# Will this change to a Trainium2 kernel pass its check?

The kernel runs 4 model parts in a row (aimv2, gmlpb, mamba370, rnnt) on the 8 cores of one Trainium2 chip. It is written with Tile and Bass and kept as a source tree under src/, which a build step joins into one file. The check builds it, runs it in the instruction-level simulator with the race detector on, and compares the outputs with a reference. The source before the change passes.

## The change

~~~diff
--- a/src/aimv2/back.py
+++ b/src/aimv2/back.py
@@ -1,8 +1,10 @@
 from src.aimv2.config import DIM, HID, K
 from src.aimv2.weights import WIDE
 from src.common.env import ACT, ALU, BF16, F32
+from src.common.filler import Filler
 from src.common.section import Section, flips, product
 from src.common.tokens import AB, OWN
+from src.common.warm import warm
 HEAD = ((0, AB), (AB, OWN))
 class Project:
     def __init__(self, env):
@@ -11,7 +13,7 @@
         self.h2 = env.kept["a.h2"] = [env.tile("a.h2", [128, OWN], BF16) for _ in range(K)]
         self.rstd = env.tile("a.rstd", [128, OWN], F32)
         self.sqs = [env.tile("a.sq", [128, OWN], BF16) for _ in range(3)]
-    def part(self, sec, part, gate=None):
+    def part(self, sec, part, late, gate=None):
         env, w, mix, xo, ones, eps = self.env, self.env["a.wo"], self.env[f"a.mixr{part}"], self.env["a.xoT"], self.env["c.ones"], self.env["c.eps"]
         lo, hi = HEAD[part]
         own, x1, rstd, sqs, cell, g = slice(lo, hi), self.x1, self.rstd, self.sqs, sec.cell, env["a.vec"]["g_m"]
@@ -29,21 +31,26 @@
                 total(j - 2)
             sec.do("dve", [cps, cell(xo)], [cx1[j]], "tensor_tensor", out=x1[:, j, own], in0=ps[:, own], in1=xo[:, j, own], op=ALU.add)
             sec.do("act", [cx1[j]], [csq[j % 3]], "activation", out=sqs[j % 3][:, own], in_=x1[:, j, own], func=ACT.Square)
+            for step in late.take(1):
+                step()
         total(K - 2)
         total(K - 1)
         sec.do("act", [css, cell(eps)], [crstd], "activation", out=rstd[:, own], in_=ss, func=ACT.Ln, scale=1.0 / DIM, bias=eps[:, 0:1])
         sec.do("act", [], [crstd], "activation", out=rstd[:, own], in_=rstd[:, own], func=ACT.Exp, scale=-0.5)
-        if part:
-            sec.engine("act").preload_act_table(ACT.Silu)
-        for j in range(K):
+        def normed(j):
             sec.do("dve", [cx1[j], crstd, cell(env["a.cols"])], [cell(self.h2[j])], "scalar_tensor_tensor", out=self.h2[j][:, own], in0=x1[:, j, own], scalar=g[:, j : j + 1], in1=rstd[:, own], op0=ALU.mult, op1=ALU.mult)
+        return [lambda j=j: normed(j) for j in range(K)]
 def project(env, gate, before):
     p = Project(env)
     with Section(env, "wo") as sec:
         for step in before:
             step(sec)
-        p.part(sec, 0)
-        p.part(sec, 1, gate)
+        late = p.part(sec, 0, Filler())
+        warm(env, sec, 4, 0)
+        last = p.part(sec, 1, Filler(late), gate)
+        sec.engine("act").preload_act_table(ACT.Silu)
+        for step in last:
+            step()
 def hidden(env, chunks, first, last, filler):
     h2 = env["a.h2"]
     hid = env.kept.setdefault("a.hid", []) or env["a.hid"]
--- a/src/aimv2/embed.py
+++ b/src/aimv2/embed.py
@@ -14,13 +14,12 @@
     nc, mine = env.nc, env["a.own"]
     xoT = env.keep("a.xoT", [128, K, tokens.OWN], BF16)
     steps = []
-    for b, (lo, hi) in enumerate(((0, tokens.AB), (tokens.AB, tokens.OWN))):
+    for lo, hi in ((0, tokens.AB), (tokens.AB, tokens.OWN)):
         n = hi - lo
         xo = env.tile("a.xo", [n, DIM], BF16)
         nc.sync.dma_start(out=xo[:], in_=mine[lo:hi, :])
-        def step(sec, b=b, lo=lo, hi=hi, n=n, xo=xo):
-            bank, ident = sec.bank(env.banks[b]), env["c.ident"]
-            tr = env.banks[b][:].bitcast(BF16)[:, 0 : K * n].rearrange("p (k t) -> p k t", k=K)
+        def step(sec, ps, bank, lo=lo, hi=hi, n=n, xo=xo):
+            ident, tr = env["c.ident"], ps.bitcast(BF16)[:, 0 : K * n].rearrange("p (k t) -> p k t", k=K)
             sec.pe([sec.cell(xo), sec.cell(ident)], [bank], flips([tr[:, k, :] for k in range(K)], [xo[:, 128 * k : 128 * (k + 1)] for k in range(K)], ident[0:n, 0:n]))
             sec.do("dve", [bank], [sec.cell(xoT)], "tensor_copy", out=xoT[:, :, lo:hi], in_=tr)
         steps.append(step)
--- a/src/aimv2/front.py
+++ b/src/aimv2/front.py
@@ -112,9 +112,10 @@
             self.scores(2)
             self.group(0, 2, t[0], self.ct[0], "dve")
             self.rounds(0, SPLIT, filler)
-    def emit_rest(self):
+    def emit_rest(self, own):
         with Section(self.env, "front2") as self.sec:
             Attend.cells(self, self.sec)
-            self.rounds(SPLIT, ROWS + 2, Filler())
+            flips = [lambda sec, n=n, step=step: step(sec, self.s[n][:, 0:FREE], self.cs[n]) for n, step in enumerate(own)]
+            self.rounds(SPLIT, ROWS + 2, Filler(flips))
 SPLIT = 8
 
--- a/src/mamba370/plan.py
+++ b/src/mamba370/plan.py
@@ -10,7 +10,8 @@
     Buf("m.wze", KJ * VAL * 2, "a.down", "m.ssm"),
     Buf("m.wue", KJ * UCOLS * 2, "a.down", "m.ssm"),
     Buf("m.wdte", KJ * OWN_HEADS * 2, "a.down", "m.ssm"),
-    Buf("m.wo", KO // 2 * DIM * 2, "g.pos", "r.rec", bufs=2),
+    Buf("m.wo0", KO // 2 * DIM * 2, "a.down", "r.rec"),
+    Buf("m.wo1", KO // 2 * DIM * 2, "g.pos", "r.rec"),
     Buf("m.cols", 64 * 4, "a.f0", "m.out"),
     Buf("m.cols.raw", 256, "a.f0", "a.f3"),
     Buf("m.conv", UT * TAPS * 256, "a.f2", "m.ssm"),
--- a/src/mamba370/weights.py
+++ b/src/mamba370/weights.py
@@ -36,7 +36,7 @@
     env.keep("m.conv", [128, UT, TAPS, 128], BF16)
 def load_out(env, half):
     n = KO // 2
-    w = env.tile("m.wo", [128, n, DIM], BF16)
+    w = env.tile(f"m.wo{half}", [128, n, DIM], BF16)
     env.stream.load(w, (w[:], tiles(env.ins["mamba370_w_o"][128 * n * half : 128 * n * (half + 1)])))
     env.kept.setdefault("m.wo", []).append(w)
 def diagonals(env):
--- a/src/schedule.py
+++ b/src/schedule.py
@@ -53,13 +53,13 @@
     attention.emit(Filler(permute))
     heads.send(env["a.mix0"][:])
     heads = embed.exchange(env, 1)
-    attention.emit_rest()
+    attention.emit_rest(own)
     loads.gate_up(env, 3, 0)
     loads.gate_up(env, 3, 1)
     heads.send(env["a.mix1"][:])
     env.whole_banks()
     arrived = Gate(env, "heads")
-    back.project(env, arrived, [env["a.vec"].step] + own)
+    back.project(env, arrived, [env["a.vec"].step])
     env.stream.hold(arrived)
     for c in (4, 5):
         loads.gate_up(env, c, 0)
@@ -78,6 +78,7 @@
     folds = Filler(mamba_weights.fold(env))
     for name in ("side", "main", "out"):
         gmlpb_weights.load(env, name)
+    mamba_weights.load_out(env, 0)
     back.down(env, 0, 2, folds)
     back.down(env, 2, 4, Filler())
     back.rows(env, 0, 0, 4, 0)
@@ -90,13 +91,10 @@
     mixed = outer.exchange(env, 0)
     inner.main_half(env)
     run_steps(env, "small", folds.rest() + mamba_weights.small(env), 18)
-    arrived = Gate(env, "side")
-    outer.mix(env, 0, arrived)
+    outer.mix(env, 0)
     mixed.send(env["g.mixed0"][:])
     mixed = outer.exchange(env, 1)
     outer.mix(env, 1)
-    env.stream.hold(arrived)
-    mamba_weights.load_out(env, 0)
     mixed.send(env["g.mixed1"][:])
     rows = enter.exchange(env)
     run_steps(env, "gain", mamba_weights.gain(env, 0), 9)
@@ -119,7 +117,7 @@
     gated.send(env["m.prod"][:].rearrange("p r f t -> p r (f t)"))
     emit.store(env)
     Store(env, 1).send([(env["g.y"][:], 0, ("grid", "tail", "b"))])
-    run_steps(env, "states", mamba_weights.gain(env, 1) + states + recur.opening(env), 5)
+    run_steps(env, "states", states + recur.opening(env) + mamba_weights.gain(env, 1), 3)
     leave.project(env)
     recur.run(env, Filler(leave.rest(env)))
     Store(env, 2).send([(env["m.y"][:], 0, ("grid", "tail"))])
~~~

## Review

The diff makes Project.part return the h2 steps and take a Filler named late, and it inserts warm between the two parts. This look at src/aimv2/back.py asks which banks, cells and gate waits surround the moved steps, and whether the delayed h2 steps still see tiles that part 1 leaves alone.

~~~text
$ cat -n src/aimv2/back.py | sed -n '1,75p'
1	from src.aimv2.config import DIM, HID, K
2	from src.aimv2.weights import WIDE
3	from src.common.env import ACT, ALU, BF16, F32
4	from src.common.section import Section, flips, product
5	from src.common.tokens import AB, OWN
6	HEAD = ((0, AB), (AB, OWN))
7	class Project:
8	    def __init__(self, env):
9	        self.env = env
10	        self.x1 = env.keep("a.x1", [128, K, OWN], F32)
11	        self.h2 = env.kept["a.h2"] = [env.tile("a.h2", [128, OWN], BF16) for _ in range(K)]
12	        self.rstd = env.tile("a.rstd", [128, OWN], F32)
13	        self.sqs = [env.tile("a.sq", [128, OWN], BF16) for _ in range(3)]
14	    def part(self, sec, part, gate=None):
15	        env, w, mix, xo, ones, eps = self.env, self.env["a.wo"], self.env[f"a.mixr{part}"], self.env["a.xoT"], self.env["c.ones"], self.env["c.eps"]
16	        lo, hi = HEAD[part]
17	        own, x1, rstd, sqs, cell, g = slice(lo, hi), self.x1, self.rstd, self.sqs, sec.cell, env["a.vec"]["g_m"]
18	        crstd, cx1, csq = sec.part(rstd), sec.parts(x1, K), [cell(t) for t in sqs]
19	        banks = [(env.banks[b], sec.bank(env.banks[b])) for b in range(4, 8)]
20	        ss, css = banks[3][0][:, own], banks[3][1]
21	        def total(j):
22	            sec.pe([cell(ones), csq[j % 3]], [css], [("matmul", (ss,), dict(lhsT=ones[:], rhs=sqs[j % 3][:, own], start=j == 0, stop=j == K - 1))])
23	        for j in range(K):
24	            ps, cps = banks[j % 3]
25	            sec.pe([cell(w), cell(mix)], [cps], product(ps[:, own], [(w[:, k, 128 * j : 128 * (j + 1)], mix[:, k, :]) for k in range(K)]))
26	            if j == 0 and gate:
27	                gate.open(sec, "pe")
28	            if j > 1:
29	                total(j - 2)
30	            sec.do("dve", [cps, cell(xo)], [cx1[j]], "tensor_tensor", out=x1[:, j, own], in0=ps[:, own], in1=xo[:, j, own], op=ALU.add)
31	            sec.do("act", [cx1[j]], [csq[j % 3]], "activation", out=sqs[j % 3][:, own], in_=x1[:, j, own], func=ACT.Square)
32	        total(K - 2)
33	        total(K - 1)
34	        sec.do("act", [css, cell(eps)], [crstd], "activation", out=rstd[:, own], in_=ss, func=ACT.Ln, scale=1.0 / DIM, bias=eps[:, 0:1])
35	        sec.do("act", [], [crstd], "activation", out=rstd[:, own], in_=rstd[:, own], func=ACT.Exp, scale=-0.5)
36	        if part:
37	            sec.engine("act").preload_act_table(ACT.Silu)
38	        for j in range(K):
39	            sec.do("dve", [cx1[j], crstd, cell(env["a.cols"])], [cell(self.h2[j])], "scalar_tensor_tensor", out=self.h2[j][:, own], in0=x1[:, j, own], scalar=g[:, j : j + 1], in1=rstd[:, own], op0=ALU.mult, op1=ALU.mult)
40	def project(env, gate, before):
41	    p = Project(env)
42	    with Section(env, "wo") as sec:
43	        for step in before:
44	            step(sec)
45	        p.part(sec, 0)
46	        p.part(sec, 1, gate)
47	def hidden(env, chunks, first, last, filler):
48	    h2 = env["a.h2"]
49	    hid = env.kept.setdefault("a.hid", []) or env["a.hid"]
50	    if first == 0:
51	        hid += [env.tile("a.hid", [128, OWN], BF16) for _ in range(HID)]
52	    acts = [env.tile("a.silu", [128, OWN], F32) for _ in range(3)]
53	    wide = WIDE
54	    with Section(env, f"ffn{first}") as sec:
55	        ch2, cact = [sec.cell(t) for t in h2], [sec.cell(t) for t in acts]
56	        banks = [(env.banks[b], sec.bank(env.banks[b])) for b in range(6)]
57	        for m in range(first, last):
58	            pair, at = [chunks[m * 128 // wide, n] for n in range(2)], m * 128 % wide
59	            cpair = [sec.cell(t) for t in pair]
60	            for n in range(2):
61	                ps, cps = banks[2 * (m % 3) + n]
62	                calls = product(ps[:, 0:OWN], [(pair[n][:, k, at : at + 128], h2[k][:]) for k in range(K)])
63	                if m == 0 and n == 0:
64	                    for k, call in enumerate(calls):
65	                        sec.pe([cpair[n], ch2[k]], [cps], [call])
66	                else:
67	                    sec.pe([cpair[n], *ch2], [cps], calls)
68	            (gate, cgate), (up, cup) = banks[2 * (m % 3)], banks[2 * (m % 3) + 1]
69	            sec.do("act", [cgate], [cact[m % 3]], "activation", out=acts[m % 3][:], in_=gate[:, 0:OWN], func=ACT.Silu)
70	            sec.do("dve", [cup, cact[m % 3]], [sec.cell(hid[m])], "tensor_tensor", out=hid[m][:], in0=up[:, 0:OWN], in1=acts[m % 3][:], op=ALU.mult)
71	            for step in filler.share(last - m):
72	                step(sec)
73	def down(env, first, last, filler):
74	    hid, ws, x1 = env["a.hid"], env["a.wdown"], env["a.x1"]
75	    if first == 0:
~~~

The back.py lines showed that each step uses the part and bank cells of its Section: crstd and cx1 come from sec.part and sec.parts, and each part asks again for banks 4 to 7 through sec.bank. The diff keeps old cells alive in closures. What do the Section methods named there do on a second request, and how are orders tracked?

~~~text
$ cat -n src/common/section.py | sed -n '1,80p'
1	LANES = 2
2	ENGINES = {"pe": "tensor", "act": "scalar", "dve": "vector", "pool": "gpsimd", "sp": "sync"}
3	class Cell:
4	    def __init__(self, tile, bank=False):
5	        self.tile, self.bank = tile, bank
6	        self.wrote = None
7	        self.readers = {}
8	class Section:
9	    def __init__(self, env, name):
10	        self.env, self.name = env, name
11	        env.sections += 1
12	        self.lane = env.sections % LANES
13	        self.eng, self.sem, self.count = {}, {}, {}
14	        self.seen = {}
15	        self.cells, self.whole = [], {}
16	        self.done = {}
17	    def engine(self, e):
18	        if e not in self.eng:
19	            self.eng[e] = getattr(self.env.nc, ENGINES[e])
20	            key = (e, self.lane)
21	            if key not in self.env.lanes:
22	                self.env.lanes[key] = self.env.tc.alloc_semaphore(f"steps_{e}{self.lane}")
23	            self.sem[e], self.count[e] = self.env.lanes[key], 0
24	        return self.eng[e]
25	    def __enter__(self):
26	        self.guard = self.env.tc.tile_critical(name=self.name, done=self.done)
27	        self.guard.__enter__()
28	        return self
29	    def __exit__(self, *error):
30	        if error[0] is None:
31	            last = {}
32	            for c in self.cells:
33	                for e, n in (*c.readers.items(), *([c.wrote] if c.wrote else [])):
34	                    key = (id(c.tile), e)
35	                    last[key] = (max(n, last.get(key, (0, None))[0]), c.tile)
36	            for e in self.eng:
37	                self.done.setdefault((self.sem[e], self.count[e]), [])
38	            for (_, e), (n, tile) in last.items():
39	                self.done.setdefault((self.sem[e], n), []).append(tile)
40	        return self.guard.__exit__(*error)
41	    def part(self, tile):
42	        self.cells.append(Cell(tile))
43	        return self.cells[-1]
44	    def parts(self, tile, n):
45	        return [self.part(tile) for _ in range(n)]
46	    def cell(self, tile):
47	        return self._one(tile, False)
48	    def bank(self, tile):
49	        return self._one(tile, True)
50	    def bank_part(self, tile):
51	        self.cells.append(Cell(tile, bank=True))
52	        return self.cells[-1]
53	    def _one(self, tile, bank):
54	        if id(tile) not in self.whole:
55	            self.cells.append(Cell(tile, bank))
56	            self.whole[id(tile)] = self.cells[-1]
57	        return self.whole[id(tile)]
58	    def _wait(self, e, other, count):
59	        if self.seen.get((e, other), 0) < count:
60	            self.eng[e].wait_ge(self.sem[other], count)
61	            self.seen[e, other] = count
62	    def _waits(self, e, reads, writes):
63	        need = {}
64	        for c in (*reads, *writes):
65	            if c.wrote and (c.wrote[0] != e or e != "pe"):
66	                need[c.wrote[0]] = max(need.get(c.wrote[0], 0), c.wrote[1])
67	        for c in (*writes, *(c for c in reads if c.bank)):
68	            for other, n in c.readers.items():
69	                if other != e:
70	                    need[other] = max(need.get(other, 0), n)
71	        for other, n in need.items():
72	            self._wait(e, other, n)
73	    def _note(self, e, reads, writes):
74	        self.count[e] += 1
75	        for c in reads:
76	            c.readers[e] = self.count[e]
77	        for c in writes:
78	            c.wrote, c.readers = (e, self.count[e]), {}
79	    def do(self, e, reads, writes, call, *more, **args):
80	        engine = self.engine(e)
~~~

Section showed that cell and bank return one Cell per tile per Section, while part and parts always create fresh Cells, so crstd of part 0 stays apart from that of part 1. The diff passes self.s, self.cs and FREE to the flips. Where are these, Filler, warm and whole_banks set, and who uses them?

~~~text
$ grep -rnE 'FREE|self\.cs\b|self\.s\b|class Filler|def warm|whole_banks|Attend\.cells|warm\(|def cells|SPLIT|self\.(cm|ct|ms)\b' src
src/aimv2/config.py:6:FREE = 512
src/aimv2/config.py:7:WIDTHS = [min(FREE, TOKENS - at) for at in range(0, TOKENS, FREE)]
src/aimv2/front.py:2:from src.aimv2.config import DIM, FREE, K, ROWS, SCALE, TOKENS, WIDTHS
src/aimv2/front.py:16:    def cells(self, sec):
src/aimv2/front.py:26:    def warm(self):
src/aimv2/front.py:28:        self.sec.pe([self.sec.cell(ones)], [self.ct[1]], [("matmul", (ps,), dict(lhsT=ones[:], rhs=ones[:], start=True, stop=True)) for _ in range(WARM)])
src/aimv2/front.py:39:        self.sec.pe([self.cxn[i % 3], self.cid], [self.ct[i % 2]], flips([tr[:, k, :] for k in range(K)], [xn[:, k::K] for k in range(K)], self.env["c.ident"][:]))
src/aimv2/front.py:42:        self.sec.do("dve", [self.ct[i % 2]], [self.ch[i]], "tensor_copy", out=self.h[:, :, 128 * i : 128 * (i + 1)], in_=tr)
src/aimv2/front.py:53:        at, n = FREE * g, WIDTHS[g]
src/aimv2/front.py:68:        s0, s1, t = self.s[0], self.s[1], self.t
src/aimv2/front.py:71:            third = lambda s, g: s[:, FREE * g : FREE * (g + 1)]
src/aimv2/front.py:72:            keys = [(third(s0, 0), self.cs[0]), (third(s0, 1), self.cs[0]), (third(s0, 2), self.cs2[0])]
src/aimv2/front.py:73:            queries = (third(s1, 0), self.cs[1])
src/aimv2/front.py:74:            values = [(third(s1, 1), self.cs[1]), (third(s1, 2), self.cs2[1]), (third(s1, 0), self.cs[1])]
src/aimv2/front.py:75:            self.warm()
src/aimv2/front.py:108:            self.group(0, 1, t[1], self.ct[1], "act")
src/aimv2/front.py:113:            self.group(0, 2, t[0], self.ct[0], "dve")
src/aimv2/front.py:114:            self.rounds(0, SPLIT, filler)
src/aimv2/front.py:117:            Attend.cells(self, self.sec)
src/aimv2/front.py:118:            self.rounds(SPLIT, ROWS + 2, Filler())
src/aimv2/front.py:119:SPLIT = 8
src/aimv2/attend.py:1:from src.aimv2.config import FREE, ROWS, TOKENS, WIDTHS
src/aimv2/attend.py:20:        self.s = [env.bank("a.s", [128, 3 * FREE], F32) for _ in range(2)]
src/aimv2/attend.py:21:        self.t = [env.bank("a.t6", [128, FREE], F32), env.bank("a.t7", [128, FREE], F32)]
src/aimv2/attend.py:22:    def cells(self, sec):
src/aimv2/attend.py:30:        self.cs, self.cs2 = [b(t) for t in self.s], [b(t) for t in self.s]
src/aimv2/attend.py:31:        self.ct = [b(t) for t in self.t]
src/aimv2/attend.py:36:        s, q = self.s[i % 2], self.q[:, 128 * i : 128 * (i + 1)]
src/aimv2/attend.py:37:        parts = [product(s[:, FREE * g : FREE * g + n], [(q, self.k[:, FREE * g : FREE * g + n])]) for g, n in enumerate(WIDTHS)]
src/aimv2/attend.py:38:        self.sec.pe([self.cq[i // 4], *self.ck], [self.cs[i % 2]], parts[0] + parts[1])
src/aimv2/attend.py:41:        self.sec.do("dve", [self.cs[i % 2], self.cs2[i % 2]], [self.cstat[0][i]], "tensor_reduce", out=self.stat[:, 0, i : i + 1], in_=self.s[i % 2][:, 0:TOKENS], axis=AXIS_X, op=ALU.max, negate=True)
src/aimv2/attend.py:43:        self.sec.do("act", [self.cs[i % 2], self.cs2[i % 2], self.cstat[0][i]], [self.cp[i % 3], self.cstat[1][i]], "activation",
src/aimv2/attend.py:44:                    out=self.p[i % 3][:], in_=self.s[i % 2][:, 0:TOKENS], func=ACT.Exp, bias=self.stat[:, 0, i : i + 1], accum_out=self.stat[:, 1, i : i + 1])
src/aimv2/attend.py:51:        self.sec.pe([self.cp[i % 3], self.cid], [self.ct[part]], flips([tr[:, b - lo, :] for b in range(lo, hi)], [p[:, 128 * b : 128 * (b + 1)] for b in range(lo, hi)], self.env["c.ident"][:]))
src/aimv2/attend.py:55:        self.copy(("dve", "act")[part], [self.ct[part]], [self.cpT[i % 2][part]], self.pT[i % 2][:, lo:hi, :], tr)
src/aimv2/attend.py:57:        out, pT = self.s[buf][:, SPARE], self.pT[i % 2]
src/aimv2/attend.py:60:        self.sec.do("dve", [self.cs2[buf], self.cstat[2][i]], [self.cmx[i % 2]], "tensor_scalar", out=self.mx[i % 2][:], in0=self.s[buf][:, SPARE], scalar1=self.stat[:, 2, i : i + 1], scalar2=None, op0=ALU.mult)
src/aimv2/attend.py:63:        self.sec.pe([self.cmx[i % 2], self.cid], [self.ct[0]], flips([out], [self.mx[i % 2][:]], self.env["c.ident"][:]))
src/aimv2/attend.py:66:        self.copy("dve", [self.ct[0]], [self.cmixT[i]], self.mixT[:, 128 * i : 128 * (i + 1)], ps)
src/schedule.py:60:    env.whole_banks()
(58 lines in all)
~~~

The grep showed self.s as two bank tiles of 3 * FREE in src/aimv2/attend.py with cells cs and cs2 made there; it printed 40 of 58 lines, so the definitions of Filler and warm stayed unseen. At what point of the rounds does rounds run a filler step, and which rows of s[0] and s[1] are in flight then?

~~~text
$ cat -n src/aimv2/attend.py | sed -n '20,99p'
20	        self.s = [env.bank("a.s", [128, 3 * FREE], F32) for _ in range(2)]
21	        self.t = [env.bank("a.t6", [128, FREE], F32), env.bank("a.t7", [128, FREE], F32)]
22	    def cells(self, sec):
23	        c, b = sec.part, sec.bank_part
24	        self.cq, self.ck = [c(self.q) for _ in WIDTHS], [c(self.k) for _ in WIDTHS]
25	        self.cv = [c(self.v) for _ in WIDTHS]
26	        self.cp, self.cpT = [c(t) for t in self.p], [(c(t), c(t)) for t in self.pT]
27	        self.cstat = [[c(self.stat) for _ in range(ROWS)] for _ in range(3)]
28	        self.cmx = [c(t) for t in self.mx]
29	        self.cmixT = [c(self.mixT) for _ in range(ROWS)]
30	        self.cs, self.cs2 = [b(t) for t in self.s], [b(t) for t in self.s]
31	        self.ct = [b(t) for t in self.t]
32	        self.cid = sec.cell(self.env["c.ident"])
33	    def copy(self, e, reads, writes, out, in_):
34	        self.sec.do(e, reads, writes, "copy" if e == "act" else "tensor_copy", out=out, in_=in_)
35	    def scores(self, i):
36	        s, q = self.s[i % 2], self.q[:, 128 * i : 128 * (i + 1)]
37	        parts = [product(s[:, FREE * g : FREE * g + n], [(q, self.k[:, FREE * g : FREE * g + n])]) for g, n in enumerate(WIDTHS)]
38	        self.sec.pe([self.cq[i // 4], *self.ck], [self.cs[i % 2]], parts[0] + parts[1])
39	        self.sec.pe([self.cq[i // 4], *self.ck], [self.cs2[i % 2]], parts[2])
40	    def top(self, i):
41	        self.sec.do("dve", [self.cs[i % 2], self.cs2[i % 2]], [self.cstat[0][i]], "tensor_reduce", out=self.stat[:, 0, i : i + 1], in_=self.s[i % 2][:, 0:TOKENS], axis=AXIS_X, op=ALU.max, negate=True)
42	    def exp(self, i):
43	        self.sec.do("act", [self.cs[i % 2], self.cs2[i % 2], self.cstat[0][i]], [self.cp[i % 3], self.cstat[1][i]], "activation",
44	                    out=self.p[i % 3][:], in_=self.s[i % 2][:, 0:TOKENS], func=ACT.Exp, bias=self.stat[:, 0, i : i + 1], accum_out=self.stat[:, 1, i : i + 1])
45	    def divide(self, i):
46	        self.sec.do("dve", [self.cstat[1][i]], [self.cstat[2][i]], "reciprocal", out=self.stat[:, 2, i : i + 1], in_=self.stat[:, 1, i : i + 1])
47	    def turn(self, i, part):
48	        lo, hi = PARTS[part]
49	        tr = self.t[part][:].bitcast(BF16)[:, 0 : 128 * (hi - lo)].rearrange("p (b t) -> p b t", b=hi - lo)
50	        p = self.p[i % 3]
51	        self.sec.pe([self.cp[i % 3], self.cid], [self.ct[part]], flips([tr[:, b - lo, :] for b in range(lo, hi)], [p[:, 128 * b : 128 * (b + 1)] for b in range(lo, hi)], self.env["c.ident"][:]))
52	    def turned(self, i, part):
53	        lo, hi = PARTS[part]
54	        tr = self.t[part][:].bitcast(BF16)[:, 0 : 128 * (hi - lo)].rearrange("p (b t) -> p b t", b=hi - lo)
55	        self.copy(("dve", "act")[part], [self.ct[part]], [self.cpT[i % 2][part]], self.pT[i % 2][:, lo:hi, :], tr)
56	    def mixed(self, i, buf):
57	        out, pT = self.s[buf][:, SPARE], self.pT[i % 2]
58	        self.sec.pe([*self.cv, *self.cpT[i % 2]], [self.cs2[buf]], product(out, [(pT[:, r, :], self.v[:, r, :]) for r in range(ROWS)]))
59	    def divided(self, i, buf):
60	        self.sec.do("dve", [self.cs2[buf], self.cstat[2][i]], [self.cmx[i % 2]], "tensor_scalar", out=self.mx[i % 2][:], in0=self.s[buf][:, SPARE], scalar1=self.stat[:, 2, i : i + 1], scalar2=None, op0=ALU.mult)
61	    def back(self, i):
62	        out = self.t[0][:].bitcast(BF16)[:, 896:1024]
63	        self.sec.pe([self.cmx[i % 2], self.cid], [self.ct[0]], flips([out], [self.mx[i % 2][:]], self.env["c.ident"][:]))
64	    def kept(self, i):
65	        ps = self.t[0][:].bitcast(BF16)[:, 896:1024]
66	        self.copy("dve", [self.ct[0]], [self.cmixT[i]], self.mixT[:, 128 * i : 128 * (i + 1)], ps)
67	        if i in SENT:
68	            first, part = SENT[i]
69	            at, n = 128 * first, 128 * (i + 1 - first)
70	            for out, src in tokens.spread(self.mix[part], self.mixT[:, at : at + n], at, n, (0, tokens.AB)[part]):
71	                self.copy("pool" if i == 3 else "dve", self.cmixT[first : i + 1], [self.sec.part(self.mix[part])], out, src)
72	    def rounds(self, first, last, filler):
73	        for i in range(first, last):
74	            old, new = 0 < i <= ROWS, i + 2 < ROWS
75	            if i < ROWS:
76	                self.turn(i, 0)
77	            if i > 1:
78	                self.back(i - 2)
79	            if i < ROWS:
80	                self.turn(i, 1)
81	            if old:
82	                self.mixed(i - 1, (i + 1) % 2)
83	            if new:
84	                self.top(i + 2)
85	            if old:
86	                self.divided(i - 1, (i + 1) % 2)
87	            if i < ROWS:
88	                self.turned(i, 0)
89	                self.turned(i, 1)
90	            if i > 1:
91	                self.kept(i - 2)
92	            if new:
93	                self.exp(i + 2)
94	            if i + 3 < ROWS:
95	                self.scores(i + 3)
96	            if i + 1 < ROWS:
97	                self.divide(i + 1)
98	            for step in filler.take(1):
99	                step(self.sec)
~~~

The rounds lines showed that the filler step runs last in each round, after exp(i + 2) where one is issued. emit_rest calls Attend.cells for section front2, which makes cs[0] and cs[1] afresh, so they do not carry the readers noted in section front to the flip. Open hazards: bytes of a.xo, a.xoT, a.h2, a.rstd and m.wo0, the xo DMA wait, the removed side gate, late order. Where does src/aimv2/plan.py place the a. tiles among these?

~~~text
$ grep -rnE 'Buf\(|"a\.down"|"a\.(f0|f1|f2|f3|wo)", "|STEPS|ORDER|PHASES' src/aimv2/plan.py
5:DOWN_FIRST = ("a.wo", "a.f0", "a.f0", "a.f0")
6:LAST = ("a.f0", "a.f1", "a.f1", "a.f2", "a.f3", "a.f3")
7:FIRST = ("a.embed", "a.embed", "a.embed", "a.attend", "a.wo", "a.wo")
9:    Buf("a.x", 2048, "a.embed", "a.embed", bufs=10),
10:    Buf("a.xn", 2048, "a.embed", "a.embed", bufs=3),
11:    Buf("a.junk", 2048, "a.embed", "a.embed"),
12:    Buf("a.ss1", ROWS * 4, "a.embed", "a.embed"),
13:    Buf("a.rstd1", ROWS * 4, "a.embed", "a.embed"),
14:    Buf("a.h", K * TOKENS * 2, "a.embed", "a.embed"),
15:    Buf("a.wqkv", K * 384 * 2, "a.embed", "a.embed"),
16:    Buf("a.q", TOKENS * 2, "a.embed", "a.attend"),
17:    Buf("a.k", TOKENS * 2, "a.embed", "a.attend"),
18:    Buf("a.v", ROWS * 128 * 2, "a.embed", "a.attend"),
19:    Buf("a.p", TOKENS * 2, "a.embed", "a.attend", bufs=3),
20:    Buf("a.pT", ROWS * 128 * 2, "a.embed", "a.attend", bufs=2),
21:    Buf("a.soft", ROWS * 12, "a.embed", "a.attend"),
22:    Buf("a.mx", 256, "a.embed", "a.attend", bufs=2),
23:    Buf("a.mixT", TOKENS * 2, "a.embed", "a.attend"),
24:    Buf("a.mix0", 8 * AB * 2, "a.embed", "a.wo"),
25:    Buf("a.mix1", 8 * C * 2, "a.embed", "a.wo"),
26:    Buf("a.mixr0", 8 * AB * 2, "a.embed", "a.wo"),
27:    Buf("a.mixr1", 8 * C * 2, "a.embed", "a.wo"),
28:    Buf("a.wo", K * 1024 * 2, "a.embed", "a.wo"),
29:    Buf("a.xo", 2048, "a.embed", "a.wo", bufs=2),
30:    Buf("a.xoT", K * OWN * 2, "a.embed", "a.wo"),
31:    Buf("a.x1", K * OWN * 4, "a.wo", "a.emit"),
32:    Buf("a.sq", OWN * 2, "a.wo", "a.wo", bufs=3),
33:    Buf("a.rstd", OWN * 4, "a.wo", "a.wo"),
34:    Buf("a.h2", OWN * 2, "a.wo", "a.f3", bufs=K),
35:    Buf("a.silu", OWN * 4, "a.f0", "a.f3", bufs=3),
36:    Buf("a.hid", OWN * 2, "a.f0", "a.emit", bufs=HID),
37:    Buf("a.yT", OWN * 2, "a.down", "g.out", bufs=K),
38:    Buf("a.yAB", 2048, "a.down", "end"),
39:    Buf("a.yC", 2048, "a.down", "end"),
40:    Buf("a.ga", K * 2, "a.embed", "a.embed"),
41:    Buf("a.cols", K * 4, "a.embed", "a.wo"),
42:    Buf("a.cols.raw", 256, "a.embed", "a.wo"),
47:        BUFS.append(Buf(f"a.w{_n}{_c}", K * _wide * 2, FIRST[_c], LAST[_c]))
49:    BUFS.append(Buf(f"a.wdown{_n}", -(-HID // DOWN) * 2048, DOWN_FIRST[_n], "a.emit"))
~~~

The rounds lines left the stream and gate handling open. The diff removes Gate(env, "side") with env.stream.hold(arrived) and moves load_out(env, 0) ahead of back.down. How does the schedule order these loads, exchanges, gates and fillers?

~~~text
$ cat -n src/schedule.py | sed -n '36,115p'
36	    embed.columns(env)
37	    loads.rows(env, 0, 3)
38	    loads.qkv(env)
39	    loads.rows(env, 3, 10)
40	    loads.wo(env)
41	    loads.gate_up(env, 0, 0)
42	    loads.gate_up(env, 0, 1)
43	    embed.own_rows(env)
44	    permute = gmlpb_weights.load_positions(env)
45	    loads.gate_up(env, 1, 0)
46	    own = embed.own_steps(env)
47	    loads.gate_up(env, 1, 1)
48	    vectors = gmlpb_weights.vectors(env)
49	    loads.gate_up(env, 2, 0)
50	    loads.gate_up(env, 2, 1)
51	    heads = embed.exchange(env, 0)
52	    attention = front.Front(env)
53	    attention.emit(Filler(permute))
54	    heads.send(env["a.mix0"][:])
55	    heads = embed.exchange(env, 1)
56	    attention.emit_rest()
57	    loads.gate_up(env, 3, 0)
58	    loads.gate_up(env, 3, 1)
59	    heads.send(env["a.mix1"][:])
60	    env.whole_banks()
61	    arrived = Gate(env, "heads")
62	    back.project(env, arrived, [env["a.vec"].step] + own)
63	    env.stream.hold(arrived)
64	    for c in (4, 5):
65	        loads.gate_up(env, c, 0)
66	        loads.gate_up(env, c, 1)
67	    mamba_weights.vectors(env)
68	    for n in range(4):
69	        loads.down(env, n)
70	    side = inner.exchange(env)
71	    sums = gmlpb_weights.sums(env)
72	    first = Filler(vectors, gmlpb_weights.positions(env), sums[:2])
73	    back.hidden(env, env["a.chunks"], 0, 12, first)
74	    mamba_weights.load(env)
75	    taps, shift = mamba_weights.diagonals(env), gmlpb_weights.shift(env)
76	    second = Filler(sums[2:], [env["m.vec"].step], taps[:6], shift[:1], taps[6:10], shift[1:2], taps[10:14], shift[2:], taps[14:])
77	    back.hidden(env, env["a.chunks"], 12, 22, second)
78	    folds = Filler(mamba_weights.fold(env))
79	    for name in ("side", "main", "out"):
80	        gmlpb_weights.load(env, name)
81	    back.down(env, 0, 2, folds)
82	    back.down(env, 2, 4, Filler())
83	    back.rows(env, 0, 0, 4, 0)
84	    inner.norm(env)
85	    back.down(env, 4, 6, Filler())
86	    inner.flip(env)
87	    back.down(env, 6, 8, Filler())
88	    inner.side(env)
89	    side.send(env["g.sent"][:].rearrange("p (s f) -> p s f", s=8))
90	    mixed = outer.exchange(env, 0)
91	    inner.main_half(env)
92	    run_steps(env, "small", folds.rest() + mamba_weights.small(env), 18)
93	    arrived = Gate(env, "side")
94	    outer.mix(env, 0, arrived)
95	    mixed.send(env["g.mixed0"][:])
96	    mixed = outer.exchange(env, 1)
97	    outer.mix(env, 1)
98	    env.stream.hold(arrived)
99	    mamba_weights.load_out(env, 0)
100	    mixed.send(env["g.mixed1"][:])
101	    rows = enter.exchange(env)
102	    run_steps(env, "gain", mamba_weights.gain(env, 0), 9)
103	    back.rows(env, 0, 4, 8, 0)
104	    back.rows(env, 1, 0, 8, 1)
105	    arrived = Gate(env, "mixed")
106	    outer.project(env, arrived)
107	    env.stream.hold(arrived)
108	    mamba_weights.load_out(env, 1)
109	    states = rnnt_weights.vectors(env)
110	    enter.norm(env)
111	    rows.send(env["m.own"][:].rearrange("p k t -> p (k t)"))
112	    gated = mixer.exchange(env)
113	    outer.rows(env)
114	    arrived = Gate(env, "rows")
115	    core.run(env, arrived, 12)
~~~

The plan gave a.xo and a.xoT from a.embed to a.wo and a.h2 from a.wo to a.f3, so the flip writes stay inside those lifetimes. The schedule showed stream.hold(arrived) before load_out(env, 0) and again before load_out(env, 1). The diff drops the first one. Which semaphores and queues do load and hold use, and what does a held load wait for?

~~~text
$ cat -n src/common/stream.py | sed -n '1,70p'
1	RING = 12
2	class Gate:
3	    def __init__(self, env, name):
4	        self.sem = env.tc.alloc_semaphore(f"gate_{name}")
5	    def open(self, sec, engine):
6	        sec.engine(engine).nop().then_inc(self.sem, 1)
7	class Stream:
8	    def __init__(self, env):
9	        self.env = env
10	        self.sems = [env.tc.alloc_semaphore(f"load{n}") for n in range(RING)]
11	        self.count, self.gate = 0, None
12	    def hold(self, gate):
13	        self.gate = gate
14	    def load(self, tile, *pairs):
15	        env, sync, sem = self.env, self.env.nc.sync, self.sems[self.count % RING]
16	        with env.tc.tile_critical(name=f"load{self.count}", done={(sem, 16 * len(pairs)): [tile]}):
17	            if self.gate is not None:
18	                sync.wait_ge(self.gate.sem, 1)
19	            for out, in_ in pairs:
20	                sync.dma_start(out=out, in_=in_).then_inc(sem, 16)
21	        self.count, self.gate = self.count + 1, None
22	        return tile
23	def tiles(ap, p=128):
24	    return ap.rearrange("(k p) m -> p k m", p=p)
~~~

Stream showed RING = 12 shared load semaphores, each raised by 16 per pair, and a gate wait only on the first load after hold. So the load 12 places before load_out(env, 0) shares its semaphore, and readers of that tile may now come later. Which functions in src/mamba370/weights.py load?

~~~text
$ grep -rnE 'stream\.load|def (take|rest|share|load\w*|gate_up|down|rows|warm|run_steps|mix|gain|place|pack|whole_banks)\(|Buf\("(g|m)\.(w|pos|in|main|side|out)|^    for .*(range|zip|enumerate).*:$|^(SBUF|LIMIT|ROWS|KO|DIM) =' src/mamba370/weights.py
11:    for j in range(TAPS):
28:def load(env):
32:    env.stream.load(wu, (wu[:, :, 0:VAL], own), (wu[:, :, VAL:], tiles(ins["mamba370_w_u"][:, 2048:2304])))
35:        env.stream.load(w, (w[:], tiles(ins["mamba370_" + name][:])))
37:def load_out(env, half):
40:    env.stream.load(w, (w[:], tiles(env.ins["mamba370_w_o"][128 * n * half : 128 * n * (half + 1)])))
73:def gain(env, half):
~~~

The grep stayed inside src/mamba370/weights.py, so Filler, warm, mix and run_steps stay open. It showed stream.load at lines 32, 35 (in load) and 40 (in load_out). The load 12 places before load_out(env, 0) is still uncounted. Which other functions call stream.load, who reads m.wo, and what does warm take?

~~~text
$ grep -rnE 'stream\.load\(|"m\.wo|def (take|rest|share|warm|run_steps|mix|whole_banks)\(|class Filler|banks\[b|for step in|return \[?self\.steps|self\.steps|ORDER =|STAGES|KO(, \w+)* =|RING|for name in \(' src
src/aimv2/front.py:26:    def warm(self):
src/aimv2/weights.py:12:        env.stream.load(xs[i], (xs[i][:], env.ins["aimv2_x"][128 * i : 128 * (i + 1), :]))
src/aimv2/weights.py:15:    env.stream.load(w, *((w[:, n], env.ins["aimv2_w_" + name][:].rearrange("(p k) m -> p k m", k=K)) for n, name in ((1, "k"), (0, "q"), (2, "v"))))
src/aimv2/weights.py:18:    env.stream.load(w, (w[:], tiles(env.ins["aimv2_w_o"][:])))
src/aimv2/weights.py:22:    env.stream.load(t, (t[:], tiles(env.ins["aimv2_w_" + name][:, lo:hi])))
src/aimv2/weights.py:27:    env.stream.load(w, (w[:], tiles(env.ins["aimv2_w_down"][:])[:, lo:hi]))
src/aimv2/embed.py:22:            bank, ident = sec.bank(env.banks[b]), env["c.ident"]
src/aimv2/embed.py:23:            tr = env.banks[b][:].bitcast(BF16)[:, 0 : K * n].rearrange("p (k t) -> p k t", k=K)
src/aimv2/attend.py:98:            for step in filler.take(1):
src/aimv2/back.py:19:        banks = [(env.banks[b], sec.bank(env.banks[b])) for b in range(4, 8)]
src/aimv2/back.py:43:        for step in before:
src/aimv2/back.py:56:        banks = [(env.banks[b], sec.bank(env.banks[b])) for b in range(6)]
src/aimv2/back.py:71:            for step in filler.share(last - m):
src/aimv2/back.py:85:            for step in filler.take(2):
src/aimv2/back.py:91:        ps, cps = env.banks[bank], sec.bank(env.banks[bank])
src/schedule.py:14:STAGES = """a.embed a.attend a.wo a.f0 a.f1 a.f2 a.f3 a.down a.emit g.in g.pos g.out m.in m.proj m.ssm m.out r.in r.rec r.head end""".split()
src/schedule.py:26:        env = Env(tc, ins, outs, Arena(tc, stack, STAGES, BUFS, BANKS))
src/schedule.py:79:    for name in ("side", "main", "out"):
src/schedule.py:117:    for name in ("w_back", "w_in", "w_o", "w_mup", "w_mdown"):
src/schedule.py:129:def run_steps(env, name, steps, warming):
src/schedule.py:131:        for step in steps:
src/common/warm.py:1:def warm(env, sec, count, bank=3):
src/common/warm.py:4:    upper, ps = env["c.upper"], env.banks[bank] if isinstance(bank, int) else bank
src/common/filler.py:1:class Filler:
src/common/filler.py:4:    def take(self, n):
src/common/filler.py:7:    def share(self, left):
src/common/filler.py:9:    def rest(self):
src/common/stream.py:1:RING = 12
src/common/stream.py:10:        self.sems = [env.tc.alloc_semaphore(f"load{n}") for n in range(RING)]
src/common/stream.py:15:        env, sync, sem = self.env, self.env.nc.sync, self.sems[self.count % RING]
src/common/vectors.py:17:        ps = self.env.banks[bank] if isinstance(bank, int) else bank
src/common/env.py:33:    def whole_banks(self):
src/gmlpb/weights.py:20:        env.stream.load(w, (w[:], tiles(env.ins["gmlpb_w_out0"][:], OWN)))
src/gmlpb/weights.py:24:        env.stream.load(w, (w[:], src[:, :, lo : lo + HALF]))
src/gmlpb/weights.py:28:    env.stream.load(raw, (raw[:], tiles(w[:])))
src/gmlpb/outer.py:8:def mix(env, f, gate=None):
src/mamba370/config.py:9:KO = INNER // 128
src/mamba370/project.py:5:ORDER = (2, 3, 0, 1)
src/mamba370/plan.py:13:    Buf("m.wo", KO // 2 * DIM * 2, "g.pos", "r.rec", bufs=2),
src/mamba370/leave.py:7:    wo, got, ps = env["m.wo"], env["m.got"][:].rearrange("p r f t -> p (r f) t"), env.banks[1 + j // KJ]
(54 lines in all)
~~~

The order side, main, out, load_out(env, 0) is the same stream order as before, so ring positions do not shift. warm takes (env, sec, count, bank). The first stage of m.wo0 is now a.down, so its bytes decide. Which other Bufs start in an a stage, with what sizes, and how large is the arena?

~~~text
$ grep -rnE 'Buf\(f?"[^a][^"]*", .*"a\.|^(AB|OWN|C|HID|INNER|DIM|VAL|K|KO|KJ|UCOLS|DOWN|HALF|WIDE|TAPS|UT|TOKENS|LIMIT|SBUF|SIZE|BYTES|AB, .*) = |Buf\("g\.w|192|raise |class Arena|def place|min\(.*(at|free)' src
src/aimv2/config.py:2:K = DIM // 128
src/aimv2/config.py:4:HID = HIDDEN // 128
src/aimv2/config.py:7:WIDTHS = [min(FREE, TOKENS - at) for at in range(0, TOKENS, FREE)]
src/aimv2/weights.py:4:WIDE = 512
src/aimv2/weights.py:6:DOWN = 4
src/schedule.py:16:    Buf("c.ident", 256, "a.embed", "end"),
src/schedule.py:17:    Buf("c.ones", 256, "a.embed", "end"),
src/schedule.py:18:    Buf("c.upper", 1024, "a.embed", "end"),
src/schedule.py:19:    Buf("c.minus_half", 4, "a.embed", "end"),
src/schedule.py:20:    Buf("c.eps", 4, "a.embed", "end"),
src/common/tokens.py:5:AB = A + B
src/common/tokens.py:6:OWN = A + B + C
src/common/arena.py:35:def place(bufs, order, tries=400):
src/common/arena.py:43:    raise AssertionError(f"no room for {stuck}")
src/common/arena.py:44:class Arena:
src/gmlpb/config.py:2:K = DIM // 128
src/gmlpb/config.py:3:OWN = 96
src/gmlpb/plan.py:4:    Buf("g.wside", K * HALF * 2, "a.f2", "g.in"),
src/gmlpb/plan.py:5:    Buf("g.wmain", K * HALF * 2, "a.f3", "g.in"),
src/gmlpb/plan.py:6:    Buf("g.wout", U * DIM * 2, "a.f3", "g.out"),
src/gmlpb/plan.py:7:    Buf("g.bias", (WIDE + DIM) * 2, "a.embed", "g.out"),
src/gmlpb/plan.py:8:    Buf("g.cols", 16 * 4, "a.embed", "g.out"),
src/gmlpb/plan.py:9:    Buf("g.cols.raw", 256, "a.embed", "a.f1"),
src/gmlpb/plan.py:10:    Buf("g.fcols", 4 * 4, "a.embed", "g.out"),
src/gmlpb/plan.py:11:    Buf("g.fcols.raw", 192, "a.embed", "a.f1"),
src/gmlpb/plan.py:12:    Buf("g.praw", 6 * TOKENS * 2, "a.embed", "a.f3"),
src/gmlpb/plan.py:13:    Buf("g.perm", TOKENS * 2, "a.embed", "a.f1", bufs=6),
src/gmlpb/plan.py:14:    Buf("g.wpos", 8 * TOKENS * 2, "a.f0", "g.pos"),
src/gmlpb/plan.py:15:    Buf("g.bpos", TOKENS * 2, "a.embed", "g.in"),
src/gmlpb/plan.py:16:    Buf("g.bpos0", TOKENS * 2, "a.embed", "a.attend"),
src/gmlpb/plan.py:17:    Buf("g.shift", FT * TOKENS * 4, "a.f2", "g.pos"),
src/gmlpb/plan.py:18:    Buf("g.total", 48, "a.f0", "a.f3"),
src/gmlpb/plan.py:19:    Buf("g.parts", 24, "a.f0", "a.f3"),
src/gmlpb/plan.py:20:    Buf("g.spread", TOKENS * 4, "a.f2", "a.f3"),
src/gmlpb/plan.py:21:    Buf("g.plain", TOKENS * 4, "a.f2", "a.f3"),
src/gmlpb/plan.py:22:    Buf("g.stat", 3 * 6 * 4, "a.down", "g.in", bufs=2),
src/gmlpb/plan.py:23:    Buf("g.row", 16, "a.down", "g.in", bufs=2),
src/gmlpb/plan.py:24:    Buf("g.n", DIM * 2, "a.down", "g.in"),
src/gmlpb/plan.py:25:    Buf("g.h", K * OWN * 2, "a.down", "g.in"),
src/gmlpb/plan.py:28:    Buf("g.got", HALF * 2, "a.f0", "g.pos"),
(67 lines in all)
~~~

The grep listed Bufs from a.embed to a.down and src/common/arena.py line 43, which refuses a plan with no room, but it printed 40 of 67 lines, with some constants and without the arena size. Do the constants, the Mamba Bufs that start by g.in and the size check in arena.py leave room for m.wo0 at a.down?

~~~text
$ grep -rnE '^(A|AB|OWN|B|C|A, B.*|DIM|HIDDEN|HID|INNER|KO|KJ|K|VAL|UCOLS|U|FT|HALF|WIDE|TOKENS|ROWS|UT|TAPS|OWN_HEADS|ORDER|PARTS|SPARE|TOP|LIMIT|SBUF[A-Z_]*|ROOM|CAPACITY) =|^[A-Z, ]*, [A-Z, ]* = |Buf\("m\..*"(a\.|g\.in)|[0-9] \* 1024|<= *[A-Z]{3,}|> *[A-Z]{4,}' src
src/aimv2/config.py:1:TOKENS, DIM, HEADS, HEAD, HIDDEN = 1280, 1024, 8, 128, 2816
src/aimv2/config.py:2:K = DIM // 128
src/aimv2/config.py:3:ROWS = TOKENS // 128
src/aimv2/config.py:4:HID = HIDDEN // 128
src/aimv2/weights.py:4:WIDE = 512
src/aimv2/attend.py:5:PARTS = ((0, 4), (4, 10))
src/aimv2/attend.py:6:SPARE = slice(1280, 1408)
src/aimv2/attend.py:74:            old, new = 0 < i <= ROWS, i + 2 < ROWS
src/common/tokens.py:2:STEPS, SEQS = 10, 6
src/common/tokens.py:3:GRID, TAIL = STEPS * SEQS, 4
src/common/tokens.py:4:A, B, C = 64, 32, 64
src/common/tokens.py:5:AB = A + B
src/common/tokens.py:6:OWN = A + B + C
src/common/arena.py:2:SBUF_BYTES = 207 * 1024
src/common/arena.py:31:        if at + b.size > SBUF_BYTES:
src/gmlpb/config.py:1:TOKENS, DIM, WIDE, HALF = 768, 512, 3072, 1536
src/gmlpb/config.py:2:K = DIM // 128
src/gmlpb/config.py:3:OWN = 96
src/gmlpb/config.py:5:FT = FEAT // OWN
src/gmlpb/config.py:6:U = HALF // OWN
src/mamba370/config.py:1:TOKENS, HALF, DIM = 512, 512, 1024
src/mamba370/config.py:2:HEADS, HEAD, STATE = 32, 64, 128
src/mamba370/config.py:3:OWN_HEADS = HEADS // 8
src/mamba370/config.py:4:VAL = OWN_HEADS * HEAD
src/mamba370/config.py:6:UT = VT + 2
src/mamba370/config.py:7:INNER = 2048
src/mamba370/config.py:8:KJ = HALF // 128
src/mamba370/config.py:9:KO = INNER // 128
src/mamba370/config.py:11:TAPS = 4
src/mamba370/config.py:12:OWN = 64
src/mamba370/project.py:5:ORDER = (2, 3, 0, 1)
src/mamba370/plan.py:3:UCOLS = UT * 128
src/mamba370/plan.py:5:    Buf("m.wz", 2 * KJ * VAL * 2, "a.f2", "g.pos"),
src/mamba370/plan.py:6:    Buf("m.wu", 2 * KJ * UCOLS * 2, "a.f2", "g.pos"),
src/mamba370/plan.py:7:    Buf("m.wdt", 2 * KJ * OWN_HEADS * 2, "a.f2", "g.pos"),
src/mamba370/plan.py:8:    Buf("m.halfg", 2 * KJ * 4, "a.f2", "g.pos"),
src/mamba370/plan.py:9:    Buf("m.wtmp", UCOLS * 4, "a.f2", "g.pos", bufs=2),
src/mamba370/plan.py:10:    Buf("m.wze", KJ * VAL * 2, "a.down", "m.ssm"),
src/mamba370/plan.py:11:    Buf("m.wue", KJ * UCOLS * 2, "a.down", "m.ssm"),
src/mamba370/plan.py:12:    Buf("m.wdte", KJ * OWN_HEADS * 2, "a.down", "m.ssm"),
(55 lines in all)
~~~

SBUF_BYTES is 207 * 1024 and m.wo0 takes 16 // 2 * 1024 * 2 = 16384 bytes; the printed sizes do not prove that placement succeeds, so room stays open. ROWS is 10, so rounds 8 to 11 run no scores. How many loads does load issue at lines 32 to 35, and which tiles and banks does gain touch, now run last of the states steps?

~~~text
$ cat -n src/mamba370/weights.py | sed -n '26,92p'
26	    nc.gpsimd.affine_select(out=half[:], in_=half[:], pattern=[[1, 128]], compare_op=ALU.is_ge, fill=0.0, base=0, channel_multiplier=-64)
27	    nc.gpsimd.affine_select(out=half[:], in_=half[:], pattern=[[-1, 128]], compare_op=ALU.is_ge, fill=0.0, base=63, channel_multiplier=64)
28	def load(env):
29	    ins, pid, cols = env.ins, env.pid, UT * 128
30	    wu = env.keep("m.wu", [128, 2 * KJ, cols], BF16)
31	    own = tiles(ins["mamba370_w_u"][:, bass.ds(pid * VAL, VAL)])
32	    env.stream.load(wu, (wu[:, :, 0:VAL], own), (wu[:, :, VAL:], tiles(ins["mamba370_w_u"][:, 2048:2304])))
33	    for key, name, n in (("m.wz", "w_z", VAL), ("m.wdt", "w_dt", OWN_HEADS)):
34	        w = env.keep(key, [128, 2 * KJ, n], BF16)
35	        env.stream.load(w, (w[:], tiles(ins["mamba370_" + name][:])))
36	    env.keep("m.conv", [128, UT, TAPS, 128], BF16)
37	def load_out(env, half):
38	    n = KO // 2
39	    w = env.tile("m.wo", [128, n, DIM], BF16)
40	    env.stream.load(w, (w[:], tiles(env.ins["mamba370_w_o"][128 * n * half : 128 * n * (half + 1)])))
41	    env.kept.setdefault("m.wo", []).append(w)
42	def diagonals(env):
43	    vec, table, ident = env["m.vec"], env["m.cols"], env["c.ident"]
44	    half, out = env.keep("m.halfg", [128, 2 * KJ], F32), env["m.conv"]
45	    def halve(sec):
46	        sec.do("dve", [sec.cell(table)], [sec.cell(half)], "tensor_scalar", out=half[:], in0=vec["g_a"], scalar1=0.5, scalar2=None, op0=ALU.mult)
47	    def diagonal(sec, f, j):
48	        tap = vec[f"val{j}"][:, f : f + 1] if f < VT else vec[f"pg{j}"][:, f - VT : f - VT + 1]
49	        sec.do("dve", [sec.cell(ident), sec.cell(table)], [sec.part(out)], "tensor_scalar", out=out[:, f, j, :], in0=ident[:], scalar1=tap, scalar2=None, op0=ALU.mult)
50	    return [halve] + [lambda sec, f=f, j=j: diagonal(sec, f, j) for f in range(UT) for j in range(TAPS)]
51	def fold(env):
52	    table = env["m.cols"]
53	    tmps = [env.tile("m.wtmp", [128, UT * 128], F32) for _ in range(2)]
54	    outs = {dst: env.keep(dst, [128, KJ, n], BF16) for _, dst, n in FOLDED}
55	    def add(sec, src, dst, n, j):
56	        w, out, whole = env[src], outs[dst], tmps[j % 2]
57	        g, cg = (env["m.halfg"], sec.cell(env["m.halfg"])) if src == "m.wz" else (env["m.vec"]["g_a"], sec.cell(table))
58	        t = whole[:, 0:n]
59	        sec.do("dve", [sec.cell(w), cg], [sec.cell(whole)], "tensor_scalar", out=t, in0=w[:, KJ + j, :], scalar1=g[:, KJ + j : KJ + j + 1], scalar2=None, op0=ALU.mult)
60	        sec.do("dve", [sec.cell(w), sec.cell(whole)], [sec.part(out)], "scalar_tensor_tensor", out=out[:, j, :], in0=w[:, j, :], scalar=g[:, j : j + 1], in1=t, op0=ALU.mult, op1=ALU.add)
61	    return [lambda sec, a=a, b=b, n=n, j=j: add(sec, a, b, n, j) for a, b, n in FOLDED for j in range(KJ)]
62	def small(env):
63	    out, skips = env.keep("m.a", [128, OWN_HEADS], F32), env.keep("m.dskip", [128, VT, 128], BF16)
64	    raw, half, skip, ident = env["m.araw"], env["m.half"], env["m.skipr"], env["c.ident"]
65	    def step(sec):
66	        sec.do("act", [sec.cell(raw)], [sec.cell(out)], "activation", out=out[:], in_=raw[:], func=ACT.Exp)
67	        sec.do("dve", [], [sec.cell(out)], "tensor_scalar", out=out[:], in0=out[:], scalar1=-1.0, scalar2=None, op0=ALU.mult)
68	        ps, bank = env.banks[7], sec.bank(env.banks[7])
69	        sec.pe([sec.cell(half), sec.cell(skip)], [bank], [("matmul", (ps[:, 0:VT],), dict(lhsT=half[:], rhs=skip[:], start=True, stop=True))])
70	        for f in range(VT):
71	            sec.do("dve", [bank, sec.cell(ident)], [sec.cell(skips)], "tensor_scalar", out=skips[:, f, :], in0=ident[:], scalar1=ps[:, f : f + 1], scalar2=None, op0=ALU.mult)
72	    return [step]
73	def gain(env, half):
74	    table, g, n = env["m.cols"], env["m.vec"]["g_o"], KO // 2
75	    wo = env["m.wo"][half]
76	    def step(sec, k):
77	        col = g[:, n * half + k : n * half + k + 1]
78	        sec.do("dve", [sec.cell(table)], [sec.part(wo)], "tensor_scalar", out=wo[:, k, :], in0=wo[:, k, :], scalar1=col, scalar2=None, op0=ALU.mult)
79	    return [lambda sec, k=k: step(sec, k) for k in range(n)]
~~~

The last lines answer both points: load issues three stream loads (lines 32 and 35, the latter twice), and each gain step is one DVE tensor_scalar in place on m.wo[half], with no PSUM bank. Still open are arena packing, the bodies of Filler, warm and run_steps, and Tile's entry waits. Does the whole changed kernel pass its check?

## Verdict

1. The flips move from section wo to front2. a.xo and a.xoT live from a.embed to a.wo (plan.py:29-30). ROWS is 10 and SPLIT 8, so rounds 8 to 11 issue no scores, top or exp. Flips write inside columns 0:FREE under cs; mixed and divided use SPARE 1280:1408 under cs2. The last score readers ran in the earlier section, so Tile likely orders them at entry (not read).
2. The part 0 h2 steps run inside part 1. Their crstd and cx1 are separate part cells (section.py:41-45), and the DVE step waits for their writers. Parts use disjoint column slices; bank 7 and a.sq keep shared cells. The Silu preload still follows Exp.
3. load_out(0) loses the side gate. Its stream position is unchanged: four down, three Mamba and likely three gmlpb loads precede it, so RING = 12 reaches back to gate_up(5, 0), read by hidden(12, 22), which the program places earlier. mix has gate=None.
4. m.wo0 lives from a.down, 16384 bytes against SBUF_BYTES 207 * 1024. Packing is the weightiest open risk; place has tries=400, and room likely suffices.
5. gain(1) moves behind opening: it is DVE in place on m.wo[1], without a bank, and stays before leave.project. The opening body was not read.
6. The warm and Filler bodies stay unread; likely harmless. The changed kernel likely passes.

Forecast: passes.

## The check

~~~text
tile_stack_aimv2_gmlpb_mamba370_rnnt.py: 40 modules, 1870 lines
Relative error of output 0 in the simulator: 3.250e-03
Relative error of output 1 in the simulator: 5.164e-03
Relative error of output 2 in the simulator: 6.909e-03
Relative error of output 3 in the simulator: 8.130e-03
1 passed
~~~

## What the pass rests on

The check passed with 4 outputs in tolerance, so that question is answered. The flips now use the cell that emit_rest passes in. How does the changed step in src/aimv2/embed.py name its reads and writes?

~~~text
$ cat -n src/aimv2/embed.py | sed -n '10,30p'
10	    env.kept["a.vec"] = Columns(env, "a.cols", [("g_m", rows_of(env.ins["aimv2_g_m"][:]))])
11	def own_rows(env):
12	    env.kept["a.own"] = tokens.own_rows_in_dram(env, "a_own_rows", env.ins["aimv2_x"], tokens.OWN, env.pid)
13	def own_steps(env):
14	    nc, mine = env.nc, env["a.own"]
15	    xoT = env.keep("a.xoT", [128, K, tokens.OWN], BF16)
16	    steps = []
17	    for lo, hi in ((0, tokens.AB), (tokens.AB, tokens.OWN)):
18	        n = hi - lo
19	        xo = env.tile("a.xo", [n, DIM], BF16)
20	        nc.sync.dma_start(out=xo[:], in_=mine[lo:hi, :])
21	        def step(sec, ps, bank, lo=lo, hi=hi, n=n, xo=xo):
22	            ident, tr = env["c.ident"], ps.bitcast(BF16)[:, 0 : K * n].rearrange("p (k t) -> p k t", k=K)
23	            sec.pe([sec.cell(xo), sec.cell(ident)], [bank], flips([tr[:, k, :] for k in range(K)], [xo[:, 128 * k : 128 * (k + 1)] for k in range(K)], ident[0:n, 0:n]))
24	            sec.do("dve", [bank], [sec.cell(xoT)], "tensor_copy", out=xoT[:, :, lo:hi], in_=tr)
25	        steps.append(step)
26	    return steps
27	def exchange(env, part):
28	    got = env.keep(f"a.mixr{part}", [128, 8, (tokens.AB, tokens.C)[part]], BF16)
29	    return Exchange(env, f"heads{part}", got[:], rearrange="R p S t -> S p R t")
~~~

The step at src/aimv2/embed.py lines 21 to 24 answers the question: PE writes the transposes under bank, and the DVE copy at line 24 reads under bank. In round 8, the latest PE wait of DVE before it is divided(7), behind mixed(7), which PE runs before the flip. Does taking bank from the reads leave the copy unordered?

The change hands cs[n] of front2 to the flip, and the read of that cell at embed.py line 24 makes DVE wait for the PE transposes into s[n]. No step between the transposes and the copy supplies that order: in round 8 the last PE count that DVE waited for is mixed(7), ahead of the flip. Without the read, the copy to a.xoT can start while PE still writes the bank, and the race detector should report PE against DVE on PSUM.

~~~diff
--- a/src/aimv2/embed.py
+++ b/src/aimv2/embed.py
@@ -21,7 +21,7 @@
         def step(sec, ps, bank, lo=lo, hi=hi, n=n, xo=xo):
             ident, tr = env["c.ident"], ps.bitcast(BF16)[:, 0 : K * n].rearrange("p (k t) -> p k t", k=K)
             sec.pe([sec.cell(xo), sec.cell(ident)], [bank], flips([tr[:, k, :] for k in range(K)], [xo[:, 128 * k : 128 * (k + 1)] for k in range(K)], ident[0:n, 0:n]))
-            sec.do("dve", [bank], [sec.cell(xoT)], "tensor_copy", out=xoT[:, :, lo:hi], in_=tr)
+            sec.do("dve", [], [sec.cell(xoT)], "tensor_copy", out=xoT[:, :, lo:hi], in_=tr)
         steps.append(step)
     return steps
 def exchange(env, part):
~~~

The build should succeed, and the simulator run should stop with RaceCondition between the PE transposes into the a.s bank and the DVE tensor_copy at src/aimv2/embed.py line 24, likely at the first flip in front2.

~~~text
tile_stack_aimv2_gmlpb_mamba370_rnnt.py: 40 modules, 1870 lines
E   concourse.bass_interp.WorkerRaceCondition: Worker process crashed during simulation: 1 (exit code 1), 2 (exit code 1), 3 (exit code 1), 4 (exit code 1), 5 (exit code 1), 6 (exit code 1), 7 (exit code 1), 8 (exit code 1)
E   Worker 1 raised bass_rust.PsumBankConflict: PSUM bank conflict (core 0): DVE READ(a_s_268) and the earlier PE WRITE(a_s_268) both use PSUM bank 0, partitions 0-31, and nothing orders them: the earlier instruction is PE instruction #575 and engine DVE is only synchronized with PE instructions through #567. Two engines may not access one 2048-byte PSUM bank within the same 32-partition quadrant at the same time, reads included and whether or not their bytes overlap (here partitions 0-127 on PE and 0-127 on DVE): the bank is one single-ported RAM per partition and the hardware does not arbitrate. On trn2 the NEFF runs to completion and NRT reports TRAINIUM_NC_ERROR_TYPE_PSUM_COLLISION (NRT_EXEC_COMPLETED_WITH_ERR, code 1004), a colliding read can return corrupted data and a colliding Activation or DVE write is mostly dropped; measured for every pairing of a PE write, an Activation read or write and a DVE read or write in one block, clean across quadrants and across banks. Order the two with a semaphore wait, or put them on different banks. (neuron-cc's scheduler fences such pairs, i
E   Prior Instruction I-1253 :  PE Matmult out=[dt.bfloat16@a_s_268_set+672:[[3072, 128], [1, 96]]] in=[dt.bfloat16@c_ident_105_set:[[128, 96], [1, 96]], dt.bfloat16@a_xo_220_set+896:[[1024, 96], [1, 128]]] start_tensor_calc=True stop_tensor_calc=True is_transpose=True tile_size=(128, 128) tile_position=(0, 0)  update:S[steps_pe0]++1 layer=timed_kernel
E   Current Instruction I-1254 : DVE TensorCopy out=[dt.bfloat16@a_xoT_219_set:[[1280, 128], [160, 8], [1, 96]]] in=[dt.bfloat16@a_s_268_set:[[3072, 128], [1, 768]]]  update:S[steps_dve0]++1 layer=timed_kernel
E   Prior WRITE AP: PhysicalAccessPattern(ap=[[3072, 128], [1, 96]], offset=672, dtype=dt.bfloat16, dynamic_ap_info=None, memref='a_s_268', memsetref='a_s_268_set', shape_register=None, bass_ap=None)
E   Current READ AP: PhysicalAccessPattern(ap=[[3072, 128], [1, 768]], offset=0, dtype=dt.bfloat16, dynamic_ap_info=None, memref='a_s_268', memsetref='a_s_268_set', shape_register=None, bass_ap=None)
E   Prior Instruction Traceback:
E     File "test_sim_stack_aimv2_gmlpb_mamba370_rnnt.py", line 1161, in test_tile_stack_aimv2_gmlpb_mamba370_rnnt
E       _rtest()
E     File "test_sim_stack_aimv2_gmlpb_mamba370_rnnt.py", line 867, in test_tile_stack_aimv2_gmlpb_mamba370_rnnt
E       _ret = tile_stack_aimv2_gmlpb_mamba370_rnnt_kernel(tc, ins, outs)
E     File "src/main.py:19, in tile_stack_aimv2_gmlpb_mamba370_rnnt_kernel
E       schedule__run(tc, ins, outs)
E     File "src/schedule.py:29, in schedule__run
E       schedule__layers(env)
E     File "src/schedule.py:56, in schedule__layers
E       attention.emit_rest(own)
E     File "src/aimv2/front.py:119, in emit_rest
E       self.rounds(aimv2_front__SPLIT, aimv2_config__ROWS + 2, common_filler__Filler(flips))
E     File "src/aimv2/attend.py:99, in rounds
E       step(self.sec)
E     File "src/aimv2/front.py:118, in <lambda>
E       flips = [lambda sec, n=n, step=step: step(sec, self.s[n][:, 0:aimv2_config__FREE], self.cs[n]) for n, step in enumerate(own)]
E     File "src/aimv2/embed.py:23, in step
E       sec.pe([sec.cell(xo), sec.cell(ident)], [bank], common_section__flips([tr[:, k, :] for k in range(aimv2_config__K)], [xo[:, 128 * k : 128 * (k + 1)] for k in range(aimv2_config__K)], ident[0:n, 0:n]))
E     File "src/common/section.py:90, in pe
E       ins = getattr(engine, call)(*more, **args)
E   Current Instruction Traceback:
E     File "test_sim_stack_aimv2_gmlpb_mamba370_rnnt.py", line 1161, in test_tile_stack_aimv2_gmlpb_mamba370_rnnt
E       _rtest()
E     File "test_sim_stack_aimv2_gmlpb_mamba370_rnnt.py", line 867, in test_tile_stack_aimv2_gmlpb_mamba370_rnnt
E       _ret = tile_stack_aimv2_gmlpb_mamba370_rnnt_kernel(tc, ins, outs)
E     File "src/main.py:19, in tile_stack_aimv2_gmlpb_mamba370_rnnt_kernel
E       schedule__run(tc, ins, outs)
E     File "src/schedule.py:29, in schedule__run
E       schedule__layers(env)
E     File "src/schedule.py:56, in schedule__layers
E       attention.emit_rest(own)
E     File "src/aimv2/front.py:119, in emit_rest
E       self.rounds(aimv2_front__SPLIT, aimv2_config__ROWS + 2, common_filler__Filler(flips))
...
E       sec.do("dve", [], [sec.cell(xoT)], "tensor_copy", out=xoT[:, :, lo:hi], in_=tr)
E     File "src/common/section.py:82, in do
E       ins = getattr(engine, call)(*more, **args)
E   (The other workers' errors are in this exception's `raised`, and on stderr.)
1 failed
~~~

## Why

In the changed kernel, emit_rest in src/aimv2/front.py passes cs[n] to the flip step in src/aimv2/embed.py. The PE transposes write s[n] under that cell and the DVE copy into a.xoT reads under it, so _waits in src/common/section.py makes DVE wait for PE's count. That version passed. With only the copy's read list emptied, the run failed with PsumBankConflict on PSUM bank 0: DVE was synchronized with PE through #567, while the conflicting transpose was #575. The runs do not isolate the delayed h2 steps, the removed side gate, the early load_out(env, 0), the placement of m.wo0 or the later gain steps. In these runs, the flip copy held where its reads named the bank cell that the PE transposes wrote, and failed where they did not.

Read before the verdict: src/aimv2/back.py:1-75, src/common/section.py:1-80, src/aimv2/attend.py:20-99, src/schedule.py:36-115, src/common/stream.py:1-70, src/mamba370/weights.py:26-92.
